# Will this change to a Trainium2 kernel pass its check?

The kernel runs 3 model parts in a row (pe, gru, lumina) on the 8 cores of one Trainium2 chip. It is written with Tile and Bass and kept as a source tree under src/, which a build step joins into one file. The check builds it, runs it in the instruction-level simulator with the race detector on, and compares the outputs with a reference. The source before the change passes.

## The change

~~~diff
--- a/src/common/norms.py
+++ b/src/common/norms.py
@@ -22,6 +22,7 @@
             wide = self.stat[:, 0:1, :].to_broadcast([p, n, t])
             centered.append(L.dve("tensor_tensor", out=self.c[:, here], in0=self.x[:, here], in1=wide, op=ALU.subtract, after=[mean]))
             square = L.act("activation", out=self.sq[:, here], in_=self.c[:, here], func=ACTF.Square, after=[centered[-1]])
+            self.squared = square
             for j in range(n * i, n * i + n):
                 last = j == k - 1
                 mark = L.pe("matmul", self.sums[:, 1], lhsT=L.kit.const.ones[:], rhs=self.sq[:, j], start=j == 0, stop=last, after=[square], mark=last)
--- a/src/common/stream.py
+++ b/src/common/stream.py
@@ -1,15 +1,29 @@
+from src.common.names import nbytes
+PIECE = 4096
 class Stream:
     def __init__(self, kit, queue, depth):
         self.kit, self.queue, self.n = kit, queue, 0
         self.ring = [kit.tc.alloc_semaphore(f"stream{i}") for i in range(depth)]
     def load(self, items, queue=None):
         for tile, parts in items:
-            sems = [self.ring[(self.n + i) % len(self.ring)] for i in range(len(parts))]
-            self.n += len(parts)
-            assert len(set(sems)) == len(sems)
-            with self.kit.tc.tile_critical(name=f"load{self.n}", done={(sem, 16): [tile[:]] for sem in sems}):
-                for sem, (out, src) in zip(sems, parts):
-                    (queue or self.queue).dma_start(out=out, in_=src).then_inc(sem, 16)
+            pieces = [piece for part in parts for piece in _pieces(*part)]
+            for first in range(0, len(pieces), len(self.ring)):
+                self._start(tile, pieces[first : first + len(self.ring)], queue or self.queue)
+    def _start(self, tile, pieces, queue):
+        sems = [self.ring[(self.n + i) % len(self.ring)] for i in range(len(pieces))]
+        self.n += len(pieces)
+        with self.kit.tc.tile_critical(name=f"load{self.n}", done={(sem, 16): [tile[:]] for sem in sems}):
+            for sem, (out, src) in zip(sems, pieces):
+                queue.dma_start(out=out, in_=src).then_inc(sem, 16)
+def _pieces(out, src):
+    if len(out.shape) < 3:
+        return [(out, src)]
+    _, k, n = out.shape
+    row = n * nbytes(out.dtype)
+    if k * row <= PIECE:
+        return [(out, src)]
+    step = max(1, PIECE // row)
+    return [(out[:, i : min(i + step, k)], src[:, i : min(i + step, k)]) for i in range(0, k, step)]
 def whole(tile, src):
     return tile, [(tile[:], src)]
 
--- a/src/lumina/attention.py
+++ b/src/lumina/attention.py
@@ -5,34 +5,41 @@
 def attend(f, tail):
     L, lu = f.L, f.kit.lumina
     free = [f.values, f.turned, tail]
-    weights = []
-    for h in range(HEADS):
-        weights.append(_weights(f, h, free))
+    scored = [_scores(f, h, free) for h in range(HEADS)]
+    weighted = [_exponentials(f, h, scored[h]) for h in range(HEADS)]
+    turned = [_turn(f, h, weighted[h], free) for h in range(HEADS)]
     banks = [f.psum[:SPLIT, 1, :T], f.psum[:SPLIT, 2, :T]]
     marks = {}
     for h, first, n, half, row in PLACES:
         for k in range(TT):
             v = f.v[:, k, DH * h + first : DH * h + first + n]
             last = k == TT - 1
-            marks[half] = L.pe("matmul", banks[half][row : row + n], lhsT=v, rhs=f.pT[:, h, k, :], start=k == 0, stop=last, after=[weights[h], *free], mark=last)
+            marks[half] = L.pe("matmul", banks[half][row : row + n], lhsT=v, rhs=f.pT[:, h, k, :], start=k == 0, stop=last, after=[turned[h], *free], mark=last)
     for half, copy in ((0, lambda **kw: L.dve("tensor_copy", **kw)), (1, lambda **kw: L.act("copy", **kw))):
         src = banks[half].rearrange("p (i s j) -> p s i j", s=8, j=SEQ)
         copy(out=lu.mix[:, :, half].rearrange("p s (i j) -> p s i j", j=SEQ), in_=src, after=[marks[half]])
-def _weights(f, h, free):
-    L = f.L
-    scores = f.psum[:, (3, 4, 7)[h]].rearrange("p (t k) -> p t k", t=TT)
+def _bank(f, h):
+    return f.psum[:, (3, 4, 7)[h]].rearrange("p (t k) -> p t k", t=TT)
+def _scores(f, h, free):
+    L, scores = f.L, _bank(f, h)
     for t in range(TT):
         mark = L.pe("matmul", scores[:, t], lhsT=f.qkT[:, 0, h, P * t : P * t + P], rhs=f.qkT[:, 1, h, :], start=True, stop=True, after=free, mark=t == TT - 1)
-    low, total = f.small[:, h, 0], f.small[:, h, 1]
-    mark = L.dve("tensor_reduce", out=low, in_=scores, axis=AX.X, op=ALU.max, negate=True, after=[mark])
-    p = f.p[:, h]
+    return L.dve("tensor_reduce", out=f.small[:, h, 0], in_=scores, axis=AX.X, op=ALU.max, negate=True, after=[mark])
+def _exponentials(f, h, mark):
+    L, low, total, p = f.L, f.small[:, h, 0], f.small[:, h, 1], f.p[:, h]
+    scores = _bank(f, h)
     for t in range(TT):
         done = L.act("activation", out=p[:, t], in_=scores[:, t], func=ACTF.Exp, bias=low[:, t : t + 1], accum_out=total[:, t : t + 1], after=[mark])
     mark = L.dve("reciprocal", total, total, after=[done])
+    return [L.dve("tensor_scalar_mul", p[:, t], p[:, t], total[:, t : t + 1], after=[mark]) for t in range(TT)]
+def _turn(f, h, weighted, free):
+    L = f.L
     turned = f.psum[:, (5, 6, 0)[h]].bitcast(BF)[:, : TT * T].rearrange("p (k q) -> p k q", k=TT)
     for t in range(TT):
-        scaled = L.dve("tensor_scalar_mul", p[:, t], p[:, t], total[:, t : t + 1], after=[mark])
         for k in range(TT):
-            mark2 = L.turn(turned[:, k, P * t : P * t + P], p[:, t, P * k : P * k + P], after=[scaled], mark=(t, k) == (TT - 1, TT - 1))
-    return L.act("copy", out=f.pT[:, h], in_=turned, after=[mark2])
+            src = f.p[:, h, t, P * k : P * k + P]
+            mark = L.turn(turned[:, k, P * t : P * t + P], src, after=[weighted[t], *free], mark=(t, k) == (TT - 1, TT - 1))
+    if h % 2:
+        return L.dve("tensor_copy", out=f.pT[:, h], in_=turned, after=[mark])
+    return L.act("copy", out=f.pT[:, h], in_=turned, after=[mark])
 
--- a/src/lumina/back.py
+++ b/src/lumina/back.py
@@ -23,12 +23,10 @@
     x = kit.gru.yT[:, :, -LAST:]
     with L.section():
         warm(L, psum[:, 3], lu.wo[0][:, 0, 0:512], 4)
-        for i in range(HALVES):
+        marks = [_project(L, lu, psum[:, i], mixr, i) for i in range(HALVES)]
+        for i, mark in enumerate(marks):
             here = slice(KX * i, KX * i + KX)
             out = psum[:, i, : KX * OWN].rearrange("p (k t) -> p k t", k=KX)
-            for m in range(KX):
-                cols = slice(P * (KX * i + m), P * (KX * i + m) + P)
-                mark = L.group(out[:, m], ((lu.wo[j // 8][:, j % 8, cols], mixr[:, j]) for j in range(16)))
             mark = L.dve("tensor_tensor", out=lu.x2[:, here], in0=out, in1=mod(kit, 2)[:, here, None].to_broadcast(half), op=ALU.mult, after=[mark])
             mark = L.dve("tensor_tensor", out=lu.x2[:, here], in0=lu.x2[:, here], in1=x, op=ALU.add, after=[mark])
             copied = L.act("copy", out=x2b[:, here], in_=lu.x2[:, here], after=[mark])
@@ -36,12 +34,16 @@
                 norm.add(m, [copied])
         centered, root = norm.center(HALVES)
         L.act("preload_act_table_set", "silu_and_others", mark=False)
-        for i in range(HALVES):
-            here = slice(KX * i, KX * i + KX)
-            mark = L.dve("tensor_tensor", out=c[:, here], in0=c[:, here], in1=norm.rstd(KX), op=ALU.mult, after=[root, centered[i]])
-            mark = L.dve("tensor_tensor", out=c[:, here], in0=c[:, here], in1=lu.more[:, 1, here, None].to_broadcast(half), op=ALU.mult, after=[mark])
-            L.dve("tensor_tensor", out=lu.h2[:, here], in0=c[:, here], in1=mod(kit, 3)[:, here, None].to_broadcast(half), op=ALU.add, after=[mark])
+        gained = L.dve("tensor_tensor", out=c[:], in0=c[:], in1=lu.more[:, 1, :, None].to_broadcast(shape), op=ALU.mult, after=[*centered, norm.squared])
+        mark = L.dve("tensor_tensor", out=c[:], in0=c[:], in1=norm.rstd(KD), op=ALU.mult, after=[root, gained])
+        L.dve("tensor_tensor", out=lu.h2[:], in0=c[:], in1=mod(kit, 3)[:, :, None].to_broadcast(shape), op=ALU.add, after=[mark])
         L.act("activation", out=stat[:, 0], in_=stat[:, 0], func=ACTF.Copy, after=[root])
+def _project(L, lu, bank, mixr, i):
+    out = bank[:, : KX * OWN].rearrange("p (k t) -> p k t", k=KX)
+    for m in range(KX):
+        cols = slice(P * (KX * i + m), P * (KX * i + m) + P)
+        mark = L.group(out[:, m], ((lu.wo[j // 8][:, j % 8, cols], mixr[:, j]) for j in range(16)))
+    return mark
 def gather(kit):
     lu = kit.lumina
     lu.h2all = kit.arena.tile("lu_h2all", [P, 8, KD * OWN], BF)
--- a/src/pe/finish.py
+++ b/src/pe/finish.py
@@ -1,4 +1,4 @@
-from src.common.names import BF, P
+from src.common.names import BF, ENG, P
 from src.common.rank0 import to_rank0
 from src.pe.config import D, HALF, SPAN, TILES
 class Rows:
@@ -24,5 +24,5 @@
     def store(queue, parts):
         for s in range(7):
             queue.dma_start(out=out[1 + s], in_=parts[s].rearrange("a (t j) f -> (a t) j f", j=SPAN))
-    to_rank0(kit, "pe", pe.ytok[:], [2, HALF, D], store, "a p f -> p a f")
+    to_rank0(kit, "pe", pe.ytok[:], [2, HALF, D], store, "a p f -> p a f", ENG.SP)
 
--- a/src/pe/outproj.py
+++ b/src/pe/outproj.py
@@ -28,14 +28,15 @@
     centered, root = b.norm.center(2)
     b.h2_ready = []
     half = KD // 2
+    gained = [L.dve("tensor_scalar_mul", b.c[:, k], b.c[:, k], pe.cols.col("g_m", k), after=[*centered, b.norm.squared]) for k in range(KD)]
     for i in range(2):
         here = slice(half * i, half * i + half)
-        mark = L.dve("tensor_tensor", out=b.c[:, here], in0=b.c[:, here], in1=b.norm.rstd(half), op=ALU.mult, after=[root, centered[i]])
+        mark = L.dve("tensor_tensor", out=b.c[:, here], in0=b.c[:, here], in1=b.norm.rstd(half), op=ALU.mult, after=[root, *gained])
         for k in range(half * i, half * i + half):
-            gain, bias = pe.cols.col("g_m", k), pe.cols.col("b_m", k)
-            if k % 2:
-                done = L.act("activation", out=b.h2[:, k], in_=b.c[:, k], func=ACTF.Identity, bias=bias, scale=gain, after=[mark])
+            bias = pe.cols.col("b_m", k)
+            if k % 4:
+                done = L.act("activation", out=b.h2[:, k], in_=b.c[:, k], func=ACTF.Identity, bias=bias, after=[mark])
             else:
-                done = L.dve("tensor_scalar", out=b.h2[:, k], in0=b.c[:, k], scalar1=gain, scalar2=bias, op0=ALU.mult, op1=ALU.add, after=[mark])
+                done = L.dve("tensor_scalar_add", b.h2[:, k], b.c[:, k], bias, after=[mark])
             b.h2_ready.append(done)
 
~~~

## Review

The diff makes Stream.load split tiles into pieces, reorders attention and norm steps, and adds ENG.SP to to_rank0. From the diff: where are Stream, to_rank0 and the class behind L defined and called?

~~~text
$ grep -rnE 'Stream\(|\.load\(|to_rank0|\.squared|^class |import.*(Lane|lanes)|def (whole|nbytes)' src
src/main.py:19:        kit.stream = Stream(kit, nc.sync, depth=16)
src/pe/front.py:1:from src.common.lanes import Lanes, Ring
src/pe/front.py:8:class Front:
src/pe/finish.py:2:from src.common.rank0 import to_rank0
src/pe/finish.py:4:class Rows:
src/pe/finish.py:27:    to_rank0(kit, "pe", pe.ytok[:], [2, HALF, D], store, "a p f -> p a f")
src/pe/back.py:1:from src.common.lanes import Lanes, Ring
src/pe/back.py:6:class Back:
src/gru/outputs.py:3:from src.common.rank0 import to_rank0
src/gru/outputs.py:51:    to_rank0(kit, "gru", gru.ytok[:], [ROWS, D], store, "p f -> p f", ENG.SP)
src/gru/run.py:1:from src.common.lanes import Lanes, Ring
src/gru/run.py:6:class Gru:
src/schedule.py:27:    kit.stream.load(pe_load.first_weights(kit))
src/schedule.py:30:    kit.stream.load(lu_load.mod_weights(kit))
src/schedule.py:31:    kit.stream.load(pe_load.early_weights(kit))
src/schedule.py:33:    kit.stream.load(pe_load.own_rows(kit, pid))
src/schedule.py:34:    kit.stream.load(pe_load.late_weights(kit))
src/schedule.py:43:    kit.stream.load(pe_load.up_weights(kit, "pe_wup2", 2))
src/schedule.py:46:    kit.stream.load(gru_load.weights(kit))
src/schedule.py:47:    kit.stream.load(lu_load.early_weights(kit))
src/schedule.py:50:    kit.stream.load(lu_load.late_weights(kit))
src/common/rank0.py:5:def to_rank0(kit, name, src, rows, store, order, engine=ENG.Pool):
src/common/kit.py:2:class Kit:
src/common/arena.py:7:class Buf:
src/common/arena.py:14:class Bank:
src/common/arena.py:30:class Arena:
src/common/stream.py:1:class Stream:
src/common/stream.py:13:def whole(tile, src):
src/common/names.py:13:def nbytes(dtype):
src/common/lanes.py:3:class Lanes:
src/common/lanes.py:65:class Ring:
src/common/constants.py:4:class Constants:
src/common/columns.py:2:class Columns:
src/common/exchange.py:2:class Exchange:
src/common/norms.py:6:class ColumnNorm:
src/build.py:43:class Module:
src/lumina/mlp.py:1:from src.common.lanes import Lanes, Ring
src/lumina/front.py:1:from src.common.lanes import Lanes
src/lumina/front.py:8:class Front:
src/lumina/finish.py:1:from src.common.lanes import Lanes
(43 lines in all)
~~~

The grep placed Stream at depth 16 in src/main.py:19, its loads in src/schedule.py:27-50, to_rank0 in src/common/rank0.py:5 and Lanes in src/common/lanes.py:3. The hunks in norms, attention, lumina/back and outproj pass through L. How does Lanes turn after and mark into orders between engines, including mark=False and group?

~~~text
$ cat -n src/common/lanes.py | sed -n '1,80p'
1	from contextlib import contextmanager
2	ENGINES = ("tensor", "vector", "scalar", "gpsimd")
3	class Lanes:
4	    def __init__(self, kit, name):
5	        self.kit, self.name = kit, name
6	        self.sems = {e: kit.tc.alloc_semaphore(f"{name}_{e}") for e in ENGINES}
7	        self.count = dict.fromkeys(ENGINES, 0)
8	        self.seen = {(a, b): 0 for a in ENGINES for b in ENGINES}
9	        self.last, self.unmarked = {}, {e: set() for e in ENGINES}
10	    @contextmanager
11	    def section(self):
12	        done = {}
13	        with self.kit.tc.tile_critical(name=self.name, done=done):
14	            yield self
15	            for tensor, marks in self.last.items():
16	                for engine, n in marks.items():
17	                    done.setdefault((self.sems[engine], n), []).append(self.kit.arena.placed[tensor][:])
18	            assert not any(self.unmarked.values()), f"unmarked at the end: {self.unmarked}"
19	    def _waits(self, engine, after):
20	        need = {}
21	        for other, n in after:
22	            if n > self.seen[engine, other]:
23	                need[other] = max(n, need.get(other, 0))
24	        for other, n in need.items():
25	            self.seen[engine, other] = n
26	        return list(need.items())
27	    def _emit(self, engine, method, after, mark, operands, args, kwargs):
28	        waits = self._waits(engine, after)
29	        issuer = getattr(self.kit.nc, engine)
30	        attach = 0 if engine == "tensor" else 1
31	        for other, n in waits[attach:]:
32	            issuer.wait_ge(self.sems[other], n)
33	        ins = getattr(issuer, method)(*args, **kwargs)
34	        for other, n in waits[:attach]:
35	            ins.wait_op(self.sems[other], n, "sem-ge")
36	        names = self.unmarked[engine]
37	        names.update(ap.tensor.name for ap in (*args, *kwargs.values(), *operands) if hasattr(ap, "tensor"))
38	        if not mark:
39	            return None
40	        ins.then_inc(self.sems[engine], 1)
41	        self.count[engine] += 1
42	        for name in names:
43	            self.last.setdefault(name, {})[engine] = self.count[engine]
44	        names.clear()
45	        return (engine, self.count[engine])
46	    def pe(self, method, *args, after=(), mark=False, **kwargs):
47	        return self._emit("tensor", method, after, mark, (), args, kwargs)
48	    def dve(self, method, *args, after=(), mark=True, **kwargs):
49	        return self._emit("vector", method, after, mark, (), args, kwargs)
50	    def act(self, method, *args, after=(), mark=True, **kwargs):
51	        return self._emit("scalar", method, after, mark, (), args, kwargs)
52	    def pool(self, method, *args, after=(), mark=True, **kwargs):
53	        after = [*after, ("gpsimd", self.count["gpsimd"])]
54	        return self._emit("gpsimd", method, after, mark, (), args, kwargs)
55	    def group(self, out, pairs, after=(), **kwargs):
56	        pairs = list(pairs)
57	        for i, (lhsT, rhs) in enumerate(pairs):
58	            last = i == len(pairs) - 1
59	            mark = self.pe("matmul", out, lhsT=lhsT, rhs=rhs, start=i == 0, stop=last, after=after if i == 0 else (), mark=last, **kwargs)
60	        return mark
61	    def turn(self, out, in_, after=(), mark=False):
62	        rows, base = in_.shape[0], in_.base_partition()
63	        ident = self.kit.const.ident[base : base + rows, base : base + rows]
64	        return self.pe("transpose", out=out, in_=in_, identity=ident, after=after, mark=mark)
65	class Ring:
66	    def __init__(self, bufs, free=None):
67	        self.bufs = bufs
68	        self.free = free or [[] for _ in bufs]
69	        self.at = -1
70	    def take(self):
71	        self.at = (self.at + 1) % len(self.bufs)
72	        return self.at, self.bufs[self.at], self.free[self.at]
73	    def give(self, at, *marks):
74	        self.free[at] = list(marks)
~~~

Lanes waits on per-engine counts, with no implicit wait between instructions of one engine except gpsimd (lines 28-35, 53). Open hazards: overwrite of c while Square reads it, PSUM reuse in attention, bank reuse in back, semaphore reuse in Stream, an SP queue block. From the attention hunk: where does tail, one of the marks that free its banks, come from?

~~~text
$ cat -n src/lumina/front.py | sed -n '1,80p'
1	from src.common.lanes import Lanes
2	from src.common.names import BF, F32, P
3	from src.common.warm import warm
4	from src.gru import outputs as gru_outputs
5	from src.gru.config import SEQ
6	from src.lumina import attention, heads
7	from src.lumina.config import DH, HEADS, KD, KX, OWN, SPLIT, T, TT
8	class Front:
9	    def __init__(self, kit):
10	        arena, lu = kit.arena, kit.lumina
11	        self.kit, self.L = kit, Lanes(kit, "lumina")
12	        self.psum = arena.bank("lu_front", [P, 8, 512], F32)
13	        self.hT = arena.tile("lu_hT", [P, KD, T], BF)
14	        shape = [P, TT, 2, HEADS, DH]
15	        self.square, self.unit, self.crossed = (arena.tile(f"lu_{n}", shape, F32) for n in ("square", "unit", "crossed2"))
16	        self.qk = arena.tile("lu_qk", shape, BF)
17	        self.root = arena.tile("lu_root", [P, TT, 2, HEADS], F32)
18	        self.v = arena.tile("lu_v", [P, TT, HEADS * DH], BF)
19	        self.qkT = arena.tile("lu_qkT", [DH, 2, HEADS, T], BF)
20	        self.p, self.pT = (arena.tile(f"lu_{n}", [P, HEADS, TT, T], BF) for n in ("p", "pT"))
21	        self.small = arena.tile("lu_small", [P, HEADS, 2, TT], F32)
22	        lu.mix = arena.tile("lu_mix", [SPLIT, 8, 2, OWN], BF)
23	def gather(kit):
24	    lu = kit.lumina
25	    lu.nall = kit.arena.tile("lu_nall", [P, 8, KX * OWN], BF)
26	    kit.exchange.gather(lu.nall[:], kit.gru.n[:].rearrange("p k t -> p (k t)"), "R p c -> S p R c")
27	def run(kit):
28	    f = Front(kit)
29	    with f.L.section():
30	        tail = gru_outputs.other_steps(f.L, kit, [f.psum[:, 3], f.psum[:, 4]])
31	        warm(f.L, f.psum[:, 5], kit.lumina.wqkv[:, 0, 0:512], 6)
32	        heads.shape_input(f)
33	        heads.project(f)
34	        for t in range(TT):
35	            heads.norm_and_turn(f, t)
36	        attention.attend(f, tail)
37	        assert SEQ * 2 == OWN
~~~

The lane class orders engines by explicit counts, so the norm hunk needs its own evidence. From the norms hunk: which mark does norm.squared keep at the end of center, and who reads c, stat and sq?

~~~text
$ cat -n src/common/norms.py | sed -n '1,50p'
1	from src.common.names import ACTF, ALU
2	def inverse_root(L, out, var, eps, scale, after):
3	    bias = L.kit.const.eps(eps, var.shape[0])
4	    mark = L.act("activation", out=out, in_=var, func=ACTF.Ln, bias=bias, scale=scale, after=after)
5	    return L.act("activation", out=out, in_=out, func=ACTF.Exp, scale=-0.5, after=[mark])
6	class ColumnNorm:
7	    def __init__(self, L, x, xb, c, sq, sums, stat, eps):
8	        self.L, self.x, self.xb, self.c, self.sq, self.sums, self.stat, self.eps = L, x, xb, c, sq, sums, stat, eps
9	        self.shape = x.shape
10	        self.scale = 1.0 / (x.shape[0] * x.shape[1])
11	    def add(self, i, after):
12	        last = i == self.shape[1] - 1
13	        ones = self.L.kit.const.ones
14	        self.mark = self.L.pe("matmul", self.sums[:, 0], lhsT=ones[:], rhs=self.xb[:, i], start=i == 0, stop=last, after=after, mark=last)
15	    def center(self, parts):
16	        L, (p, k, t) = self.L, self.shape
17	        mean = L.act("activation", out=self.stat[:, 0], in_=self.sums[:, 0], func=ACTF.Copy, scale=self.scale, after=[self.mark])
18	        n = k // parts
19	        centered = []
20	        for i in range(parts):
21	            here = slice(n * i, n * i + n)
22	            wide = self.stat[:, 0:1, :].to_broadcast([p, n, t])
23	            centered.append(L.dve("tensor_tensor", out=self.c[:, here], in0=self.x[:, here], in1=wide, op=ALU.subtract, after=[mean]))
24	            square = L.act("activation", out=self.sq[:, here], in_=self.c[:, here], func=ACTF.Square, after=[centered[-1]])
25	            for j in range(n * i, n * i + n):
26	                last = j == k - 1
27	                mark = L.pe("matmul", self.sums[:, 1], lhsT=L.kit.const.ones[:], rhs=self.sq[:, j], start=j == 0, stop=last, after=[square], mark=last)
28	        return centered, inverse_root(L, self.stat[:, 1], self.sums[:, 1], self.eps, self.scale, [mark])
29	    def rstd(self, k):
30	        p, _, t = self.shape
31	        return self.stat[:, 1:2, :].to_broadcast([p, k, t])
~~~

The earlier grep put the loads at src/schedule.py:27-50 and the to_rank0 calls in other files. From those lines: in what order do the loads, sections and the rank-0 exchange stand?

~~~text
$ cat -n src/schedule.py | sed -n '1,75p'
1	from src.gru import drive as gru_drive
2	from src.gru import load as gru_load
3	from src.gru import outputs as gru_outputs
4	from src.gru import run as gru_run
5	from src.lumina import back as lu_back
6	from src.lumina import finish as lu_finish
7	from src.lumina import front as lu_front
8	from src.lumina import load as lu_load
9	from src.lumina import mlp as lu_mlp
10	from src.lumina import modulate as lu_modulate
11	from src.lumina import rope as lu_rope
12	from src.pe import back as pe_back
13	from src.pe import finish as pe_finish
14	from src.pe import front as pe_front
15	from src.pe import load as pe_load
16	from src.pe import norm as pe_norm
17	from src.pe import outproj as pe_outproj
18	from src.pe import qkv as pe_qkv
19	def run(kit):
20	    pe_layer(kit)
21	    gru_layer(kit)
22	    lumina_layer(kit)
23	def pe_layer(kit):
24	    nc, pe = kit.nc, kit.pe
25	    pid = nc.sync.partition_id()
26	    pe_load.first_loads(kit)
27	    kit.stream.load(pe_load.first_weights(kit))
28	    pe_qkv.wide_trig(kit)
29	    lu_load.small_loads(kit)
30	    kit.stream.load(lu_load.mod_weights(kit))
31	    kit.stream.load(pe_load.early_weights(kit))
32	    pe_front.run(kit)
33	    kit.stream.load(pe_load.own_rows(kit, pid))
34	    kit.stream.load(pe_load.late_weights(kit))
35	    pe_outproj.swap(kit)
36	    pe_norm.own_residual(kit)
37	    gru_load.small_loads(kit)
38	    gru_drive.first_state(kit)
39	    lu_modulate.silu_of_condition(kit)
40	    lu_modulate.modulate(kit)
41	    lu_load.trig_loads(kit)
42	    lu_rope.tables(kit)
43	    kit.stream.load(pe_load.up_weights(kit, "pe_wup2", 2))
44	    pe_back.run(kit)
45	def gru_layer(kit):
46	    kit.stream.load(gru_load.weights(kit))
47	    kit.stream.load(lu_load.early_weights(kit))
48	    gru_run.run(kit)
49	    pe_finish.send(kit)
50	    kit.stream.load(lu_load.late_weights(kit))
51	def lumina_layer(kit):
52	    lu_front.gather(kit)
53	    lu_front.run(kit)
54	    gru_outputs.send(kit)
55	    lu_back.swap(kit)
56	    lu_back.run(kit)
57	    lu_back.gather(kit)
58	    lu_mlp.run(kit)
59	    lu_mlp.scatter(kit)
60	    lu_finish.run(kit)
61	    lu_finish.send(kit)
~~~

The Square mark kept is the last one, and counts rise in order, so it covers both halves (norms.py:24-25). Schedule.py shows nine stream loads. _pieces unpacks three dimensions and slices axis 1 of both sides. Which tiles and sources of the pe loads reach it, with what shapes?

~~~text
$ grep -rnE 'whole\(|yield|return|def |\.tile\(|rearrange|part|^(D|P|KD|HALF|TILES|FF|KX) =' src/pe/load.py
6:def first_loads(kit):
8:    pe.trig = arena.tile("pe_trig", [P, 2, TILES, 32], BF)
10:        nc.scalar.dma_start(out=pe.trig[:, i], in_=ins[name][:, :].rearrange("(p t) i -> p t i", p=P))
11:    pe.first = arena.tile("pe_first", [P, 2, KD], BF)
13:        nc.scalar.dma_start(out=pe.first[:, i], in_=ins[name][:].rearrange("(p k) -> p k", k=KD))
15:def head_weights(kit):
17:    srcs = [kit.ins[f"pe_w_{w}"][:, :].rearrange("(p k) n -> p k n", k=KD) for w in "qkv"]
18:    pe.wqkv = [kit.arena.tile("pe_wqkv", [P, KD, 128], BF, i, 3) for i in range(3)]
19:    return [whole(tile, src) for tile, src in zip(pe.wqkv, srcs)]
20:def first_weights(kit):
22:    return x[:2] + head_weights(kit) + x[2:]
23:def tokens(kit):
24:    rows = kit.ins["pe_x"][:, :].rearrange("(t p) f -> p t f", p=P)
25:    kit.pe.x = [kit.arena.tile("pe_x", [P, D], BF, t, TILES) for t in range(TILES)]
26:    return [whole(x, rows[:, t]) for t, x in enumerate(kit.pe.x)]
27:def own_rows(kit, pid):
29:    pe.xown = kit.arena.tile("pe_xown", [HALF, 2, D], BF)
30:    src = kit.ins["pe_x"][:, :].rearrange("(t s j) f -> s t j f", s=8, j=SPAN)
31:    parts = []
34:        parts.append((pe.xown[at : at + SPAN, half], src[bass.ds(pid, 1), t].rearrange("s j f -> (s j) f")))
35:    return [(pe.xown, parts)]
36:def early_weights(kit):
38:    pe.wo = kit.arena.tile("pe_wo", [P, KD, D], BF)
40:    return [whole(pe.wo, kit.ins["pe_w_o"][:, :].rearrange("(k p) n -> p k n", p=P))] + up_weights(kit, "pe_wup", 0)
41:def up_weights(kit, buf, first):
42:    up = kit.ins["pe_w_up"][:, :].rearrange("(k p) n -> p k n", p=P)
44:    tiles = [kit.arena.tile(buf, [P, KD, n], BF, i, 2) for i in range(2)]
46:    return [whole(t, up[:, :, n * i : n * i + n]) for i, t in enumerate(tiles, first)]
47:def late_weights(kit):
49:    down = ins["pe_w_down"][:, :].rearrange("(k p) n -> p k n", p=P)
51:    pe.wdown = [arena.tile("pe_wdown", [P, n, D], BF, i, 8) for i in range(8)]
52:    out = [whole(t, down[:, n * i : n * i + n]) for i, t in enumerate(pe.wdown)]
53:    return out
~~~

Schedule.py:30, 47 and 50 pass the lumina loads to the stream. What tiles, sources and dimensions do they give to _pieces?

~~~text
$ cat -n src/lumina/load.py | sed -n '1,75p'
1	from src.common.columns import Columns
2	from src.common.names import BF, P
3	from src.common.stream import whole
4	from src.lumina.config import D, DH, FF, KD, KF, MOD_TILES, QKV, SPLIT, T
5	def small_loads(kit):
6	    ins = kit.ins
7	    vectors = [("cond", ins["lumina_cond"][0, :]), ("b_mod", ins["lumina_b_mod"])]
8	    kit.lumina.cols = Columns(kit.nc, kit.arena, kit.nc.gpsimd, "lu_rows", "lu_cols", vectors)
9	def trig_loads(kit):
10	    nc, ins, lu, arena = kit.nc, kit.ins, kit.lumina, kit.arena
11	    lu.trig = arena.tile("lu_trig", [P, 2, T // P, DH // 2], BF)
12	    lu.gains = arena.tile("lu_gains", [P, 2, DH], BF)
13	    for i, name in enumerate(("cos", "sin")):
14	        nc.gpsimd.dma_start(out=lu.trig[:, i], in_=ins[f"lumina_{name}"][:, :].rearrange("(t p) i -> p t i", p=P))
15	    for i, name in enumerate(("g_qn", "g_kn")):
16	        nc.gpsimd.dma_start(out=lu.gains[:, i], in_=ins[f"lumina_{name}"][:].partition_broadcast(P))
17	def mod_weights(kit):
18	    lu = kit.lumina
19	    lu.wmod = kit.arena.tile("lu_wmod", [P, KD, MOD_TILES * P], BF)
20	    return [whole(lu.wmod, kit.ins["lumina_w_mod"][:, :].rearrange("(k p) n -> p k n", p=P))]
21	def early_weights(kit):
22	    ins, lu, arena = kit.ins, kit.lumina, kit.arena
23	    out = []
24	    lu.wqkv = arena.tile("lu_wqkv", [P, KD, QKV], BF)
25	    srcs = [ins[f"lumina_w_{w}"][:, :].rearrange("(k p) n -> p k n", p=P) for w in "qkv"]
26	    n = QKV // 3
27	    out.append((lu.wqkv, [(lu.wqkv[:, :, n * i : n * i + n], src) for i, src in enumerate(srcs)]))
28	    rows = ins["lumina_w_o"][:, :].rearrange("(r a p) n -> p (r a) n", a=2, p=SPLIT)
29	    lu.wo = [arena.tile("lu_wo", [SPLIT, 8, D], BF, i, 2) for i in range(2)]
30	    out += [whole(tile, rows[:, 8 * i : 8 * i + 8]) for i, tile in enumerate(lu.wo)]
31	    lu.wdown = arena.tile("lu_wdown", [P, KF, D], BF)
32	    out.append(whole(lu.wdown, ins["lumina_w_down"][:, :].rearrange("(k p) n -> p k n", p=P)))
33	    return out
34	def late_weights(kit):
35	    ins, lu = kit.ins, kit.lumina
36	    lu.wgu = kit.arena.tile("lu_wgu", [P, KD, 2, FF], BF)
37	    srcs = [ins[f"lumina_w_{w}"][:, :].rearrange("(k p) n -> p k n", p=P) for w in ("gate", "up")]
38	    return [(lu.wgu, [(lu.wgu[:, :, i], src) for i, src in enumerate(srcs)])]
~~~

The back hunk projects both halves into psum[:, 0] and psum[:, 1] first and rewrites all of c in place. From that hunk: where do c, x2b, sq, stat and the norm sums lie, and can any share a bank or bytes?

~~~text
$ cat -n src/lumina/back.py | sed -n '1,60p'
1	from src.common.lanes import Lanes
2	from src.common.names import ACTF, ALU, BF, F32, P
3	from src.common.norms import ColumnNorm
4	from src.common.warm import warm
5	from src.gru.config import LAST
6	from src.lumina.config import EPS, HALVES, KD, KX, OWN, SPLIT
7	from src.lumina.modulate import mod
8	def swap(kit):
9	    lu = kit.lumina
10	    lu.mixr = kit.arena.tile("lu_mixr", [SPLIT, 8, 2 * OWN], BF)
11	    kit.exchange.scatter(lu.mixr[:], lu.mix[:].rearrange("p s a t -> p s (a t)"), "R p S c -> S p R c")
12	def run(kit):
13	    arena, lu = kit.arena, kit.lumina
14	    L = Lanes(kit, "lumina_back")
15	    psum = arena.bank("lu_back", [P, 4, 512], F32)
16	    shape, half = [P, KD, OWN], [P, KX, OWN]
17	    lu.x2, x2b = arena.tile("lu_x2", shape, F32), arena.tile("lu_x2b", shape, BF)
18	    c, sq, lu.h2 = arena.tile("lu_c", shape, F32), arena.tile("lu_sq", shape, BF), arena.tile("lu_h2", shape, BF)
19	    stat = arena.tile("lu_stat", [P, 2, OWN], F32)
20	    sums = psum[:, 2, : 2 * OWN].rearrange("p (i t) -> p i t", i=2)
21	    norm = ColumnNorm(L, lu.x2[:], x2b[:], c[:], sq[:], sums, stat[:], EPS)
22	    mixr = lu.mixr[:].rearrange("p r (a t) -> p (r a) t", a=2)
23	    x = kit.gru.yT[:, :, -LAST:]
24	    with L.section():
25	        warm(L, psum[:, 3], lu.wo[0][:, 0, 0:512], 4)
26	        for i in range(HALVES):
27	            here = slice(KX * i, KX * i + KX)
28	            out = psum[:, i, : KX * OWN].rearrange("p (k t) -> p k t", k=KX)
29	            for m in range(KX):
30	                cols = slice(P * (KX * i + m), P * (KX * i + m) + P)
31	                mark = L.group(out[:, m], ((lu.wo[j // 8][:, j % 8, cols], mixr[:, j]) for j in range(16)))
32	            mark = L.dve("tensor_tensor", out=lu.x2[:, here], in0=out, in1=mod(kit, 2)[:, here, None].to_broadcast(half), op=ALU.mult, after=[mark])
33	            mark = L.dve("tensor_tensor", out=lu.x2[:, here], in0=lu.x2[:, here], in1=x, op=ALU.add, after=[mark])
34	            copied = L.act("copy", out=x2b[:, here], in_=lu.x2[:, here], after=[mark])
35	            for m in range(KX * i, KX * i + KX):
36	                norm.add(m, [copied])
37	        centered, root = norm.center(HALVES)
38	        L.act("preload_act_table_set", "silu_and_others", mark=False)
39	        for i in range(HALVES):
40	            here = slice(KX * i, KX * i + KX)
41	            mark = L.dve("tensor_tensor", out=c[:, here], in0=c[:, here], in1=norm.rstd(KX), op=ALU.mult, after=[root, centered[i]])
42	            mark = L.dve("tensor_tensor", out=c[:, here], in0=c[:, here], in1=lu.more[:, 1, here, None].to_broadcast(half), op=ALU.mult, after=[mark])
43	            L.dve("tensor_tensor", out=lu.h2[:, here], in0=c[:, here], in1=mod(kit, 3)[:, here, None].to_broadcast(half), op=ALU.add, after=[mark])
44	        L.act("activation", out=stat[:, 0], in_=stat[:, 0], func=ACTF.Copy, after=[root])
45	def gather(kit):
46	    lu = kit.lumina
47	    lu.h2all = kit.arena.tile("lu_h2all", [P, 8, KD * OWN], BF)
48	    kit.exchange.gather(lu.h2all[:], lu.h2[:].rearrange("p k t -> p (k t)"), "R p c -> S p R c")
~~~

The lumina back keeps c, x2b, sq as separate tiles (lines 17-18), with halves in banks 0 and 1 and sums in bank 2, so no shared bank appears. Piece sources in src/lumina/load.py have three dimensions. The SP hazard starts at the to_rank0 argument: what waits does it place on the named engine?

~~~text
$ cat -n src/common/rank0.py | sed -n '1,50p'
1	from concourse.replica_groups import get_cc_xor_peer_info
2	from src.common.names import ALL, BF, CORES, ENG
3	def _route(core, rank, node):
4	    return get_cc_xor_peer_info(core, rank, node_id_4=node)
5	def to_rank0(kit, name, src, rows, store, order, engine=ENG.Pool):
6	    tc, nc = kit.tc, kit.nc
7	    queue = {ENG.Pool: nc.gpsimd, ENG.SP: nc.sync}[engine]
8	    parts = nc.dram_tensor(f"{name}_parts", [CORES - 1, *rows], BF)
9	    every = parts[tuple(slice(None) for _ in parts.shape)]
10	    with tc.collective(replica_groups=ALL, shared_outs=[every], sems=1, stream=name, alternate_barrier_sems=True) as cc:
11	        (arrived,) = cc.sems
12	        for arm in tc.SwitchCoreId(list(dict.fromkeys([ENG.Pool, engine]))):
13	            rank = arm.logical % CORES
14	            if rank:
15	                to = _route(arm.logical, rank, arm.node_id_4)
16	                cc.remote_dma(
17	                    every[rank - 1].rearrange(order), src, remote_sem=arrived, pid=to.peer_pid, routing_id=to.peer_routing_id, dma_engine_mask=to.peer_dma_mask
18	                )
19	            else:
20	                masks = [_route(arm.logical ^ r, r, arm.node_id_4).peer_dma_mask for r in range(1, CORES)]
21	                cc.wait_entry_barrier(synchronizes=[every])
22	                cc.wait_inc(arrived, sum(bin(m).count("1") for m in masks), acquire=[every])
23	                store(queue, every)
~~~

Stream reuses its 16 semaphores more often once tiles are cut up. Which lines of the Tile library define tile_critical?

~~~text
$ grep -rnE 'tile_critical|critical.*(sem|done)|done.*sem|sem.*(reuse|clear)' lib/concourse
(library or docs, not printed)
~~~

In rank0.py:20-23 core 0 waits on entry and arrivals, then stores on the chosen queue; senders name no wait on core 0's weight loads. The library grep pointed to tile_rust.pyi:849 for tile_critical. What does it promise on done counts and on reuse of a semaphore by a later section?

~~~text
$ cat -n lib/concourse/tile_rust.pyi | sed -n '849,922p'
(library or docs, not printed)
~~~

The stub at tile_rust.pyi:849-855 gives only the signature and says nothing on counts or reuse, so the Stream hazard stays open. What do the pages in docs say on done and on a semaphore that several critical sections count?

~~~text
$ grep -rnE 'done=|`done`|done entr|(same|reuse).*semaphore.*(section|critical)|section.*(cumulative|count|total)' docs
(library or docs, not printed)
~~~

The page 02-tile.md, lines 147 and 157, says that done values count from the section's entry and that an increment waits for the previous section's count. That closes ring reuse. The shapes in the gru loads and the norm set-up in src/pe/back.py were not read and stay open. Does the check of the changed kernel pass?

## Verdict

1. Stream.load cuts tiles into pieces and starts at most 16 per section, the ring depth (main.py:19). Before, a part had one semaphore. Per 02-tile.md:147 and 157, counts start at section entry and increments wait for the previous section's count, so reuse is ordered. Pieces slice axis 1 of three-dimensional outputs and sources (pe/load.py:15-52, lumina/load.py:20-38). The gru load shapes were not read and stay open.
2. The gain multiply now overwrites c before root. Square reads c and feeds the sums (norms.py:24-27). Previously root covered it; now the last Square mark does, and counts rise in order (lanes.py:40-45). The product keeps its factors, and the rstd multiply waits for root and gained. Buffer placement in src/pe/back.py was not read.
3. In lumina/back.py halves use banks 0 and 1, sums bank 2, warm bank 3 (lines 20-28), so projecting both halves first overlaps nothing.
4. Attention uses banks 3, 4, 7 for scores, 5, 6, 0 for turns and 1, 2 for outputs. Each reader waits for its mark, and turns wait for free and weighted[t]. The writers behind f.values and f.turned in heads were not read, but scores still wait for free first.
5. The SP queue now waits on core 0 (rank0.py:20-23) before late weights (schedule.py:49-50). Senders wait on no such load in the lines read. This risk weighs most; it likely does not block.

Forecast: passes.

## The check

~~~text
tile_stack_pe_gru_lumina.py: 46 modules, 1697 lines
Relative error of output 0 in the simulator: 2.964e-03
Relative error of output 1 in the simulator: 3.948e-03
Relative error of output 2 in the simulator: 4.400e-03
1 passed
~~~

## What the pass rests on

The check answered that the changed kernel passes, with relative errors up to 4.400e-03. The early gain multiply in src/lumina/back.py overwrites c, which Square on the scalar engine reads (norms.py:24). With norm.squared dropped, does the race detector report that pair, or does some other order cover it?

The wait on norm.squared in the gained instruction of src/lumina/back.py keeps the vector engine from overwriting lu_c while the scalar engine still reads it in Square (norms.py:24). The marks in `centered` come from the vector engine itself and say nothing of the scalar engine's Square instructions, and on the vector engine root is first waited for by the following multiply. Without norm.squared the write to lu_c and the read by Square have no order in the section, because Lanes emits just the waits named in after. The race detector should report lu_c between the two engines.

~~~diff
--- a/src/lumina/back.py
+++ b/src/lumina/back.py
@@ -34,7 +34,7 @@
                 norm.add(m, [copied])
         centered, root = norm.center(HALVES)
         L.act("preload_act_table_set", "silu_and_others", mark=False)
-        gained = L.dve("tensor_tensor", out=c[:], in0=c[:], in1=lu.more[:, 1, :, None].to_broadcast(shape), op=ALU.mult, after=[*centered, norm.squared])
+        gained = L.dve("tensor_tensor", out=c[:], in0=c[:], in1=lu.more[:, 1, :, None].to_broadcast(shape), op=ALU.mult, after=[*centered])
         mark = L.dve("tensor_tensor", out=c[:], in0=c[:], in1=norm.rstd(KD), op=ALU.mult, after=[root, gained])
         L.dve("tensor_tensor", out=lu.h2[:], in0=c[:], in1=mod(kit, 3)[:, :, None].to_broadcast(shape), op=ALU.add, after=[mark])
         L.act("activation", out=stat[:, 0], in_=stat[:, 0], func=ACTF.Copy, after=[root])
~~~

Data race: the race detector should name RaceCondition on lu_c between the scalar engine's Square read and the vector engine's gain multiply in the lumina_back section.

~~~text
tile_stack_pe_gru_lumina.py: 46 modules, 1697 lines
E   concourse.bass_interp.WorkerRaceCondition: Worker process crashed during simulation: 1 (exit code 1), 2 (exit code 1), 3 (exit code 1), 4 (exit code 1), 5 (exit code 1), 6 (exit code 1), 7 (exit code 1), 8 (exit code 1)
E   Worker 1 raised bass_rust.RaceCondition: Single-core race (core 0)
E   WRITE(lu_c_5894) without proper synchronization with prior op READ(lu_c_5894) which is Activation instruction #187, but this WRITE is only synchronized with Activation instructions through #186.
E   Prior Instruction I-6118 : ACT Activation wait:S[lumina_back_vector]>=5 out=[dt.bfloat16@lu_sq_5895_set:[[384, 128], [1, 192]]] in=[dt.float32@lu_c_5894_set:[[384, 128], [1, 192]], 0, 1, 0] func=ActivationFunctionType.Square  update:S[lumina_back_scalar]++1 layer=timed_kernel
E   Current Instruction I-6138 : DVE TensorTensor wait:S[lumina_back_vector]>=6 out=[dt.float32@lu_c_5894_set:[[384, 128], [1, 384]]] in=[dt.float32@lu_c_5894_set:[[384, 128], [1, 384]], dt.float32@lu_more_1571_set+12:[[24, 128], [1, 12], [0, 32]]] op=AluOpType.mult  update:S[lumina_back_vector]++1 layer=timed_kernel
E   Prior READ AP: PhysicalAccessPattern(ap=[[384, 128], [1, 192]], offset=0, dtype=dt.float32, dynamic_ap_info=None, memref='lu_c_5894', memsetref='lu_c_5894_set', shape_register=None, bass_ap=None)
E   Current WRITE AP: PhysicalAccessPattern(ap=[[384, 128], [1, 384]], offset=0, dtype=dt.float32, dynamic_ap_info=None, memref='lu_c_5894', memsetref='lu_c_5894_set', shape_register=None, bass_ap=None)
E   Shadow view of prior READ:2388
E   Shadow view of current WRITE:2403
E   Prior Instruction Traceback:
E     File "test_sim_stack_pe_gru_lumina.py", line 1161, in test_tile_stack_pe_gru_lumina
E       _rtest()
E     File "test_sim_stack_pe_gru_lumina.py", line 867, in test_tile_stack_pe_gru_lumina
E       _ret = tile_stack_pe_gru_lumina_kernel(tc, ins, outs)
E     File "src/main.py:20, in tile_stack_pe_gru_lumina_kernel
E       schedule__run(kit)
E     File "src/schedule.py:22, in schedule__run
E       schedule__lumina_layer(kit)
E     File "src/schedule.py:56, in schedule__lumina_layer
E       lumina_back__run(kit)
E     File "src/lumina/back.py:35, in lumina_back__run
E       centered, root = norm.center(lumina_config__HALVES)
E     File "src/common/norms.py:24, in center
E       square = L.act("activation", out=self.sq[:, here], in_=self.c[:, here], func=common_names__ACTF.Square, after=[centered[-1]])
E     File "src/common/lanes.py:51, in act
E       return self._emit("scalar", method, after, mark, (), args, kwargs)
E     File "src/common/lanes.py:33, in _emit
E       ins = getattr(issuer, method)(*args, **kwargs)
E   Current Instruction Traceback:
E     File "test_sim_stack_pe_gru_lumina.py", line 1161, in test_tile_stack_pe_gru_lumina
E       _rtest()
E     File "test_sim_stack_pe_gru_lumina.py", line 867, in test_tile_stack_pe_gru_lumina
E       _ret = tile_stack_pe_gru_lumina_kernel(tc, ins, outs)
E     File "src/main.py:20, in tile_stack_pe_gru_lumina_kernel
E       schedule__run(kit)
E     File "src/schedule.py:22, in schedule__run
E       schedule__lumina_layer(kit)
E     File "src/schedule.py:56, in schedule__lumina_layer
E       lumina_back__run(kit)
E     File "src/lumina/back.py:37, in lumina_back__run
...
E     File "src/common/lanes.py:33, in _emit
E       ins = getattr(issuer, method)(*args, **kwargs)
E   caused by RuntimeError: in instruction I-6138: OpDebugInfo(OpDebugInfoData { op_name: None, tensorizer_id: None, filename: Some("tile_stack_pe_gru_lumina.py"), lineno: Some(436), bass_funcname: Some("common_lanes__Lanes._emit"), kernel_name: Some("test_tile_stack_pe_gru_lumina:timed_kernel"), 
E   (The other workers' errors are in this exception's `raised`, and on stderr.)
1 failed
~~~

## Why

In src/lumina/back.py the gain multiply overwrites lu_c on the vector engine, while Square in src/common/norms.py reads lu_c on the scalar engine. The wait on norm.squared, the mark of the last Square, orders the two. With it removed, the run ended in RaceCondition: the write to lu_c was synchronized with Activation instructions through #186, and the read by Square was #187. The runs do not isolate the same wait in src/pe/outproj.py, the pieces of Stream, the attention order, the early projection of both halves or the SP queue of to_rank0.

The first overwrite of the centered values in lu_c held where its after list named a scalar mark from the last Square or later (root before the change, norm.squared in the version that passed), and raced where it named just the vector marks in centered.

Read before the verdict: src/common/lanes.py:1-80, src/lumina/front.py:1-80, src/common/norms.py:1-50, src/schedule.py:1-75, src/lumina/load.py:1-75, src/lumina/back.py:1-60, src/common/rank0.py:1-50, lib/concourse/tile_rust.pyi:849-922.
